# Will this change to a Trainium2 kernel pass its check?

The kernel runs 3 model parts in a row (mamba780, stable3, mt5d) on the 8 cores of one Trainium2 chip. It is written with Tile and Bass and kept as a source tree under src/, which a build step joins into one file. The check builds it, runs it in the instruction-level simulator with the race detector on, and compares the outputs with a reference. The source before the change passes.

## The change

~~~diff
--- a/src/common/stream.py
+++ b/src/common/stream.py
@@ -43,6 +43,8 @@
                     sync.wait_ge(sem, seen[sem.num])
                 seen[sem.num] = seen.get(sem.num, 0) + 16
                 sync.dma_start(out=dst, in_=src, max_dma_last_dim=LONGEST).then_inc(sem, 16)
+    def yielding(self):
+        self.depth = SHALLOW
     def hold(self, tile):
         sync = self.core.nc.sync
         sync.keepalive_nop([sync.lower_ap(tile[:])])
--- a/src/mamba780/outproj.py
+++ b/src/mamba780/outproj.py
@@ -40,7 +40,7 @@
         self.exchange.send(y[:])
         return y0
     def store(self):
-        pool, y0 = self.core.nc.gpsimd, self.y0
-        pool.dma_start(out=self.core.outs[0][:, :], in_=y0[:, : c.D])
-        pool.tensor_copy(y0[:, c.D :], y0[:, : c.TWICE])
+        nc, y0 = self.core.nc, self.y0
+        nc.sync.dma_start(out=self.core.outs[0][:, :], in_=y0[:, : c.D])
+        nc.gpsimd.tensor_copy(y0[:, c.D :], y0[:, : c.TWICE])
 
--- a/src/mt5d/layer.py
+++ b/src/mt5d/layer.py
@@ -1,14 +1,18 @@
 from src.common.exchange import Exchange
 from src.common.types import BF, CORES, F32, P
+from src.common.warm import Warmer
 from src.mt5d import attention, mlp, norm, output
 from src.mt5d import config as c
 from src.mt5d.blocks import SLOTS
 def cross_half(core, w, x, keys, values, heads):
     columns = norm.Columns(core, w, x, 1, 7, "t_hc")
     queries = attention.Queries(core, columns.gained, w.w["cq"], SLOTS, 1, "t_cqps")
+    warm = Warmer(core, 0, "cross")
+    warm.run(4, 128)
     queries.run(3)
     root = columns.root()
     heads.place(lambda: queries.run(SLOTS.count - 3), root)
+    warm.run(4, 128)
     def scores(g, i):
         cols = slice(i * c.PIECE, (i + 1) * c.PIECE)
         return [(heads.block(g, s), keys[:, SLOTS.per_group * g + s, cols]) for s in range(SLOTS.per_group)]
@@ -27,18 +31,17 @@
     core.nc.gpsimd.memset(hidden[:, n:], 0.0)
     rows = core.arena.over("t_wqkv", [c.T, CORES, c.COLS], BF, name="t_everyy")
     by_sender = hidden[:, :n].rearrange("p (r f) -> p r f", r=CORES)
-    exchange = Exchange(core, every_h[:], every_r[:], every_x[:], by_sender, rows[:], far.buffer()[:])
+    exchange = Exchange(core, every_h[:], every_r[:], every_x[:], by_sender, far.buffer()[:], rows[:])
     columns = norm.Columns(core, w, x, 2, 1, "t_hm")
     exchange.send(columns.gained[:].rearrange("p j q -> p (j q)"))
     exchange.send(columns.root()[:])
     exchange.send(x[:].rearrange("p j q -> p (j q)"))
-    hid = mlp.hidden(core, w, every_h, every_r)
-    exchange.send(hid[:].rearrange("p m t -> p (m t)"))
+    far.part()
+    exchange.send(mlp.hidden(core, w, every_h, every_r)[:].rearrange("p m t -> p (m t)"))
     residual = output.residual(core, w, every_x)
     far.part()
+    exchange.send(far.own()[:])
     exchange.send(mlp.down(core, w, hidden, residual)[:])
-    far.part()
-    exchange.send(far.own()[:])
     core.nc.sync.dma_start(out=core.outs[2][:, :], in_=rows[:].rearrange("t r f -> t (r f)"))
     far.store()
 
--- a/src/mt5d/memory.py
+++ b/src/mt5d/memory.py
@@ -1,5 +1,5 @@
 from src.common.matmul import chain
-from src.common.transpose import transpose_blocks
+from src.common.transpose import transpose
 from src.common.types import BF, P
 from src.mt5d import config as c
 def transposed(core, w):
@@ -7,7 +7,8 @@
     out = w.region.tile([P, c.KD, c.MEM], BF, name="t_memt")
     for m in range(c.MB):
         ps = core.arena.bank(2 + m % 2, [P, c.KD, P], BF, name=f"t_memps{m}")
-        transpose_blocks(core, ps, w.mem[:, m, :], range(c.KD))
+        for j in range(c.KD):
+            transpose(core, ps[:, j, :], w.mem[:, m, j :: c.KD])
         (nc.vector.tensor_copy if m % 2 else nc.scalar.copy)(out[:, :, m * P : (m + 1) * P], ps[:])
     return out
 def keys(core, w, memt):
--- a/src/mt5d/plan.py
+++ b/src/mt5d/plan.py
@@ -31,7 +31,7 @@
         load = self.core.stream.load
         for n in ("ck", "cv"):
             w = self.w[n] = self.region.tile([P, c.KD, c.SLOT], BF, name="t_w" + n)
-            load(w, (w[:], stream.rows_by_block(self._dram(n), P)))
+            load(w, (w[:].rearrange("p j c -> p (j c)"), self._dram(n).rearrange("(p j) c -> p (j c)", p=P)))
     def load_o(self, half):
         if half == 0:
             self.o = stream.Pieces(self.core, self.region, c.KD, c.KD // 2, c.D, "t_wo")
--- a/src/schedule.py
+++ b/src/schedule.py
@@ -1,5 +1,4 @@
 from src.common.consts import Consts
-from src.common.stream import SHALLOW
 from src.common.warm import Warmer
 from src.handover import Handover
 from src.mamba780 import layer as mamba
@@ -81,7 +80,7 @@
     mix.pairs(0, 8, 4, cached)
     sc.chunk()
     cached.load_last()
-    stream.depth = SHALLOW
+    stream.yielding()
     out.load_near()
     sm.row_parts(2, sc.out)
     mix.pairs(8, 8, 6, cached)
@@ -98,7 +97,6 @@
     t.load_memory_weights()
     t.load_o(0)
     t.load_o(1)
-    t.load_cq()
     mix.group_total(2)
     mix.begin(new, new_token.v)
     mix.fold(0, 24)
@@ -112,22 +110,24 @@
     mixes = handover.mixes(mix.finish(40, 48))
     mask = mt5_self.causal(core, t)
     h_self, h_cross = Heads(core, t, PAIRS, "t_qself"), Heads(core, t, SLOTS, "t_qcross")
-    Warmer(core, 7, "mixes").run(12)
+    Warmer(core, 7, "mixes").run(20)
     x2 = handover.near(out, y0)
     memt = mt5_memory.transposed(core, t)
     far = oproj.Far(core, s, mixes, out, y0, x2)
+    stream.hold(x2)
+    t.load_cq()
+    out.load_far()
     h, root, x0 = mt5_norm.first(core, t, x2)
     rows = handover.qkv(mt5_self.project(core, t, h, root))
     handover.source(mt5_memory.keys(core, t, memt), mt5_memory.values(core, t, memt))
     stream.hold(handover.keys)
     t.load_co()
-    out.load_far()
     t.load_gate_up()
     t.load_down()
+    m_out.store()
+    far.store_near()
     Warmer(core, 7, "qkv").run(6)
     xs = mt5_self.run(core, t, rows, x0, mask, h_self)
     xc = mt5.cross_half(core, t, xs, handover.keys, handover.values, h_cross)
-    m_out.store()
-    far.store_near()
     mt5.mlp_half(core, t, xc, far)
 
--- a/src/stable3/oproj.py
+++ b/src/stable3/oproj.py
@@ -34,7 +34,7 @@
         self.every = self.w.late.tile([c.B, CORES, c.FAR], BF, name="s_rest")
         return self.every
     def store_near(self):
-        self.core.nc.gpsimd.dma_start(out=self.core.outs[1][:, : c.X2], in_=self.x2[:].rearrange("p r f -> p (r f)"))
+        self.core.nc.sync.dma_start(out=self.core.outs[1][:, : c.X2], in_=self.x2[:].rearrange("p r f -> p (r f)"))
     def store(self):
         self.core.nc.sync.dma_start(out=self.core.outs[1][:, c.X2 :], in_=self.every[:].rearrange("p r f -> p (r f)"))
 
~~~

## Review

The diff reorders src/schedule.py: load_cq and out.load_far move around stream.hold(x2), and m_out.store and far.store_near move ahead of mt5_self.run. In what order does the unchanged schedule call the loads, holds, exchanges and stores around those hunks?

~~~text
$ cat -n src/schedule.py | sed -n '56,134p'
56	    new_token.turn_queries()
57	    qkv.project(h, folded, 1, range(6))
58	    turned = new_token.queries()
59	    qkv.project(h, folded, 1, range(6, 12))
60	    spread = scores.spread_queries(core, s, tab, turned, kt)
61	    new_token.keys_and_values()
62	    out = stable_plan.Output(core)
63	    sc, sm = scores.CacheScores(core, s, kt, spread), softmax.Softmax(core, s)
64	    mix = values.Mix(core, s, tab, sm.p)
65	    sc.chunk()
66	    sc.chunk()
67	    own = new_token.own_scores()
68	    sm.row_parts(0, sc.out)
69	    kt.pump(7, "avavava", kt.BESIDE)
70	    sm.row_maximum(0, own, 2)
71	    sc.chunk()
72	    sc.chunk()
73	    sm.exponents(0, sc.out, 2)
74	    sm.row_parts(1, sc.out)
75	    kt.pump(CHUNK, "vavav", kt.BESIDE)
76	    sm.row_maximum(1, own, 2)
77	    sc.chunk()
78	    sm.exponents(1, sc.out, 2)
79	    kt.pump(CHUNK, "vavav", kt.BESIDE)
80	    mix.group_total(0)
81	    mix.pairs(0, 8, 4, cached)
82	    sc.chunk()
83	    cached.load_last()
84	    stream.depth = SHALLOW
85	    out.load_near()
86	    sm.row_parts(2, sc.out)
87	    mix.pairs(8, 8, 6, cached)
88	    sm.row_maximum(2, own, 2)
89	    handover = Handover(core, s)
90	    sm.exponents(2, sc.out, 2)
91	    new = sm.new_weights(own)
92	    mix.group_total(1)
93	    mix.pairs(16, 8, 3, cached)
94	    mix.pairs(24, 8, 4, cached)
95	    t = mt5_plan.Weights(core, t_gains, handover.mem_side)
96	    t.load_memory()
97	    t.load_qkv()
98	    t.load_memory_weights()
99	    t.load_o(0)
100	    t.load_o(1)
101	    t.load_cq()
102	    mix.group_total(2)
103	    mix.begin(new, new_token.v)
104	    mix.fold(0, 24)
105	    mix.pairs(32, 8, 6, cached)
106	    mix.fold(24, 40)
107	    mix.finish(0, 40)
108	    mix.pairs(40, 4, 3, cached)
109	    mix.fold(40, 44)
110	    mix.pairs(44, 4, 4, cached)
111	    mix.fold(44, 48)
112	    mixes = handover.mixes(mix.finish(40, 48))
113	    mask = mt5_self.causal(core, t)
114	    h_self, h_cross = Heads(core, t, PAIRS, "t_qself"), Heads(core, t, SLOTS, "t_qcross")
115	    Warmer(core, 7, "mixes").run(12)
116	    x2 = handover.near(out, y0)
117	    memt = mt5_memory.transposed(core, t)
118	    far = oproj.Far(core, s, mixes, out, y0, x2)
119	    h, root, x0 = mt5_norm.first(core, t, x2)
120	    rows = handover.qkv(mt5_self.project(core, t, h, root))
121	    handover.source(mt5_memory.keys(core, t, memt), mt5_memory.values(core, t, memt))
122	    stream.hold(handover.keys)
123	    t.load_co()
124	    out.load_far()
125	    t.load_gate_up()
126	    t.load_down()
127	    Warmer(core, 7, "qkv").run(6)
128	    xs = mt5_self.run(core, t, rows, x0, mask, h_self)
129	    xc = mt5.cross_half(core, t, xs, handover.keys, handover.values, h_cross)
130	    m_out.store()
131	    far.store_near()
132	    mt5.mlp_half(core, t, xc, far)
~~~

The schedule lines show load_cq at line 101, hold(handover.keys) at 122, out.load_far at 124 and the stores after cross_half at 130-131. The diff adds stream.yielding beside hold in src/common/stream.py. How does load queue, count, wait and hold, and is SHALLOW defined there?

~~~text
$ cat -n src/common/stream.py | sed -n '1,80p'
1	from concourse import bass
2	from src.common.types import BF, BYTES, P
3	DEPTH = 12
4	SHALLOW = 5
5	PIECE = 170_000
6	LONGEST = 2560
7	def rows_by_block(src, width):
8	    return src.rearrange("(j p) c -> p j c", p=width)
9	def columns(src, core, first, step, width):
10	    return src[:, bass.ds(core.sync_pid * step + first, width)]
11	def small(core, dst, src, engine="scalar"):
12	    return getattr(core.nc, engine).dma_start(out=dst, in_=src)
13	def pieces(dst, src):
14	    size = dst.shape[0] * BYTES[dst.dtype]
15	    for n in dst.shape[1:]:
16	        size *= n
17	    blocks = dst.shape[1] if len(dst.shape) > 2 else 1
18	    parts = min(blocks, -(-size // PIECE))
19	    if parts == 1:
20	        return [(dst, src)]
21	    rows = [slice(blocks * i // parts, blocks * (i + 1) // parts) for i in range(parts)]
22	    return [(dst[:, r, :], src[:, r, :]) for r in rows]
23	class Stream:
24	    def __init__(self, core):
25	        self.core = core
26	        self.sems = [core.tc.alloc_semaphore(f"stream{i}") for i in range(DEPTH)]
27	        self.next, self.depth = 0, DEPTH
28	    def load(self, tile, *loads):
29	        todo = [piece for dst, src in loads for piece in pieces(dst, src)]
30	        done, count = {}, {}
31	        for _ in todo:
32	            sem = self.sems[self.next % self.depth]
33	            self.next += 1
34	            count[sem.num] = count.get(sem.num, 0) + 16
35	            done[sem.num] = sem
36	        values = {(sem, count[num]): [tile] for num, sem in done.items()}
37	        sync, seen = self.core.nc.sync, {}
38	        with self.core.tc.tile_critical(done=values):
39	            first = self.next - len(todo)
40	            for i, (dst, src) in enumerate(todo):
41	                sem = self.sems[(first + i) % self.depth]
42	                if seen.get(sem.num):
43	                    sync.wait_ge(sem, seen[sem.num])
44	                seen[sem.num] = seen.get(sem.num, 0) + 16
45	                sync.dma_start(out=dst, in_=src, max_dma_last_dim=LONGEST).then_inc(sem, 16)
46	    def hold(self, tile):
47	        sync = self.core.nc.sync
48	        sync.keepalive_nop([sync.lower_ap(tile[:])])
49	class Pieces:
50	    def __init__(self, core, region, blocks, per_tile, cols, name):
51	        self.core, self.per_tile = core, per_tile
52	        self.tiles = [region.tile([P, per_tile, cols], BF, name=f"{name}{i}") for i in range(blocks // per_tile)]
53	    def load(self, src, first=0, last=None, beside=None):
54	        for i, tile in list(enumerate(self.tiles))[first:last]:
55	            rows = rows_by_block(src[i * self.per_tile * P : (i + 1) * self.per_tile * P, :], P)
56	            if beside:
57	                small(self.core, tile[:], rows, beside)
58	            else:
59	                self.core.stream.load(tile, (tile[:], rows))
60	    def block(self, k, first, last):
61	        return self.tiles[k // self.per_tile][:, k % self.per_tile, first:last]
~~~

The lines showed that load takes one semaphore count of 16 per piece, and that SHALLOW is 5 in that file, so yielding sets the same depth as line 84. The diff flattens the ck and cv loads in src/mt5d/plan.py. What does _dram give, and where do the mt5d tiles lie?

~~~text
$ cat -n src/mt5d/plan.py | sed -n '1,80p'
1	from src.common import stream, vectors
2	from src.common.types import BF, CORES, F32, P
3	from src.mt5d import config as c
4	class Gains:
5	    def __init__(self, core):
6	        self.rows = core.consts.keep.tile([3 * c.KD, P], BF, name="t_rows")
7	        for i, n in enumerate(("g_a", "g_c", "g_m")):
8	            stream.small(core, self.rows[i * c.KD : (i + 1) * c.KD, :], vectors.rows_of(core.ins["mt5d_" + n]), "gpsimd")
9	    def columns(self, core):
10	        ps = vectors.columns(core, self.rows, 1, "t_rowps")
11	        outs = [core.consts.keep.tile([P, 3, c.KD], dtype, name=n) for dtype, n in ((BF, "t_gains"), (F32, "t_gains32"))]
12	        for out in outs:
13	            core.nc.vector.tensor_copy(out[:].rearrange("p i j -> p (i j)"), ps[:])
14	        return outs
15	class Weights:
16	    def __init__(self, core, gains, mem_side):
17	        self.core = core
18	        self.region, self.mem_side = core.arena.region("tw"), mem_side
19	        self.acts = core.arena.region("l3")
20	        self.w = {}
21	        self.gains, self.gains32 = gains
22	    def load_qkv(self):
23	        w = self.w["qkv"] = self.region.tile([P, 3, c.KD, c.COLS], BF, name="t_wqkv")
24	        parts = [(w[:, i, :, :], stream.rows_by_block(self._dram(n), P)) for i, n in enumerate("qkv")]
25	        self.core.stream.load(w, *parts)
26	    def load_memory(self):
27	        load = self.core.stream.load
28	        self.mem = self.region.tile([P, c.MB, c.D], BF, name="t_mem")
29	        load(self.mem, (self.mem[:], self.core.ins["mt5d_mem"].rearrange("(p m) d -> p m d", m=c.MB)))
30	    def load_memory_weights(self):
31	        load = self.core.stream.load
32	        for n in ("ck", "cv"):
33	            w = self.w[n] = self.region.tile([P, c.KD, c.SLOT], BF, name="t_w" + n)
34	            load(w, (w[:], stream.rows_by_block(self._dram(n), P)))
35	    def load_o(self, half):
36	        if half == 0:
37	            self.o = stream.Pieces(self.core, self.region, c.KD, c.KD // 2, c.D, "t_wo")
38	        self.o.load(self._dram("o"), first=half, last=half + 1)
39	    def load_co(self):
40	        w = self.w["co"] = self.region.tile([c.SLOT, CORES * c.D], BF, name="t_wco")
41	        self.core.stream.load(w, (w[:].rearrange("p (j c) -> p j c", j=CORES), stream.rows_by_block(self._dram("co"), c.SLOT)))
42	    def load_cq(self):
43	        size = c.KD * c.D
44	        w = self.w["cq"] = self.region.tile([P, size + c.PAD], BF, name="t_wcq")
45	        self.core.nc.gpsimd.memset(w[:, size:], 0.0)
46	        self.core.stream.load(w, (w[:, :size].rearrange("p (j c) -> p j c", j=c.KD), stream.rows_by_block(self._dram("cq"), P)))
47	    def load_gate_up(self):
48	        load = self.core.stream.load
49	        for n in ("gate", "up"):
50	            w = self.w[n] = self.region.tile([P, c.KD, c.HID], BF, name="t_w" + n)
51	            load(w, (w[:], stream.rows_by_block(self._dram(n), P)))
52	    def load_down(self):
53	        load = self.core.stream.load
54	        w = self.w["down"] = self.region.tile([P, CORES * c.HB, c.COLS], BF, name="t_wdown")
55	        load(w, (w[:], stream.rows_by_block(self._dram("down"), P)))
56	    def _dram(self, n):
57	        return self.core.ins["mt5d_w_" + n][:, :]
~~~

The lines showed ck and cv come from whole DRAM inputs, and that the tiles of class Weights in plan.py come from region tw in call order, so moving load_cq shifts offsets. Named hazards: region tw order, the new Warmer in bank 0, exchange order, load_far before s_rest users, and sync order of stores. How does src/common/arena.py place regions, over-tiles and banks?

~~~text
$ cat -n src/common/arena.py | sed -n '1,80p'
1	from src.common.types import BF, BYTES, F32
2	BANK = 2048
3	SBUF_PLAN = {
4	    "kt": (0, 71_680),
5	    "vc": (71_680, 51_200),
6	    "vlast": (0, 10_240),
7	    "l1": (71_680, 51_200),
8	    "wqkv": (122_880, 38_496),
9	    "so": (122_880, 20_480),
10	    "l2b": (143_360, 17_920),
11	    "mw": (161_376, 33_952),
12	    "l2": (161_376, 33_952),
13	    "keep": (195_328, 17_248),
14	    "tw": (10_240, 61_440),
15	    "tm": (71_680, 51_200),
16	    "l3": (161_376, 33_952),
17	}
18	def size_of(shape, dtype):
19	    need = BYTES[dtype]
20	    for n in shape[1:]:
21	        need *= n
22	    return -(-need // 32) * 32
23	class Region:
24	    def __init__(self, arena, name):
25	        self.arena, self.name = arena, name
26	        self.at, self.size = SBUF_PLAN[name]
27	        self.end = self.at + self.size
28	    def tile(self, shape, dtype=BF, name=None):
29	        need = size_of(shape, dtype)
30	        assert self.at + need <= self.end, f"region {self.name} is full at {name}: {need} > {self.end - self.at}"
31	        offset, self.at = self.at, self.at + need
32	        return self.arena.place(offset, shape, dtype, name)
33	class Arena:
34	    def __init__(self, sbuf, psum):
35	        self.sbuf, self.psum = sbuf, psum
36	        self.places = {}
37	    def region(self, name):
38	        return Region(self, name)
39	    def place(self, offset, shape, dtype, name):
40	        self.places[name] = (offset, size_of(shape, dtype))
41	        return self.sbuf.tile(list(shape), dtype, offset=offset, name=name)
42	    def over(self, old, shape, dtype=BF, name=None):
43	        at, size = self.places[old]
44	        assert size_of(shape, dtype) <= size, f"{name} does not fit over {old}"
45	        return self.place(at, shape, dtype, name)
46	    def bank(self, first, shape, dtype=F32, name=None):
47	        return self.psum.tile(list(shape), dtype, offset=first * BANK, name=name)
~~~

The lines showed fixed offsets: tw spans 61440 bytes from 10240, over reuses an old tile's place, and bank puts a PSUM tile at first times 2048 in a shared pool. The diff edits src/stable3/oproj.py; the unchanged schedule passes mixes, y0 and x2 to Far (line 118). Which tiles, banks and engines do part, own, buffer and the stores use?

~~~text
$ cat -n src/stable3/oproj.py | sed -n '1,45p'
1	from concourse import bass
2	from src.common.matmul import chain
3	from src.common.types import BF, CORES, P
4	from src.stable3 import config as c
5	def residual(core, x, first, width):
6	    return core.consts.shift[:], x[:, bass.ds(core.pid * width + first, width)]
7	def head(every, h):
8	    first = h // c.HEADS * c.HEADS * c.B + h % c.HEADS
9	    return every[:, first : first + c.HEADS * (P - 1) + 1 : c.HEADS]
10	def near(core, w, every, out, x):
11	    ps = core.arena.bank(5, [P, c.NEAR], name="s_nearps")
12	    pairs = [residual(core, x, 0, c.NEAR)]
13	    chain(core.nc, ps[:], pairs + [(head(every, h), out.near[:, h, :]) for h in range(c.D // c.E)])
14	    own = w.late.tile([c.B, c.NEAR], BF, name="s_ynear")
15	    core.nc.vector.tensor_copy(own[:], ps[: c.B, :])
16	    return own
17	class Far:
18	    def __init__(self, core, w, every, out, x, x2):
19	        self.core, self.w, self.mixes, self.out, self.x, self.x2 = core, w, every, out, x, x2
20	        self.done, self.heads = 0, c.D // c.E
21	    def part(self):
22	        if self.done == 0:
23	            self.ps = self.core.arena.bank(0, [P, c.FAR], name="s_farps")
24	            lhsT, rhs = residual(self.core, self.x, c.X2, c.FAR)
25	            self.core.nc.tensor.matmul(self.ps[:], lhsT=lhsT, rhs=rhs, start=True, stop=False)
26	        for h in range(self.done, self.done + self.heads // 2):
27	            self.core.nc.tensor.matmul(self.ps[:], lhsT=head(self.mixes, h), rhs=self.out.far[h * 2 // self.heads][:, h % (self.heads // 2), :], start=False, stop=h == self.heads - 1)
28	        self.done += self.heads // 2
29	    def own(self):
30	        own = self.w.late.tile([c.B, c.FAR], BF, name="s_yfar")
31	        self.core.nc.vector.tensor_copy(own[:], self.ps[: c.B, :])
32	        return own
33	    def buffer(self):
34	        self.every = self.w.late.tile([c.B, CORES, c.FAR], BF, name="s_rest")
35	        return self.every
36	    def store_near(self):
37	        self.core.nc.gpsimd.dma_start(out=self.core.outs[1][:, : c.X2], in_=self.x2[:].rearrange("p r f -> p (r f)"))
38	    def store(self):
39	        self.core.nc.sync.dma_start(out=self.core.outs[1][:, c.X2 :], in_=self.every[:].rearrange("p r f -> p (r f)"))
~~~

The lines showed Far.part opening s_farps in bank 0 and holding it across both halves until own copies it, while the diff now starts part before mlp.hidden and puts a Warmer in bank 0. Which tiles take which PSUM bank, and which tiles lie over others, in all of src?

~~~text
$ grep -rnE '\.bank\(|arena\.over\(|Warmer\(|def run\(self|Pieces\(|far_side|late = |late\.tile|depth' src
src/stable3/norm.py:28:        ps = core.arena.bank(bank, [P, blocks, P], BF, name=f"s_xt{bank}")
src/stable3/values.py:8:        nc, t, parts = core.nc, w.late.tile, len(c.PARTS)
src/stable3/values.py:12:        self.total = core.arena.bank(5, [P, c.HEADS, c.B], name="s_lps")
src/stable3/values.py:14:        self.folded = core.arena.over("s_qspread", [P, c.PAIRS, parts, c.HEADS], BF, name="s_pv")
src/stable3/values.py:21:        core, nc, t, parts = self.core, self.core.nc, self.w.late.tile, len(c.PARTS)
src/stable3/values.py:30:        self.sums = core.arena.bank(0, [P, c.PAIRS, 2, c.HEADS], name="s_ops")
src/stable3/values.py:37:        ps = core.arena.bank(bank, [P, count, parts, c.HEADS], name=f"s_pvps{first}")
src/stable3/tables.py:23:        ps = core.arena.bank(1, [P, c.BLOCKS, c.E], BF, name="s_tableps")
src/stable3/plan.py:11:        self.late = core.arena.region("l2b")
src/stable3/fold.py:39:        ps = self.core.arena.bank(PAIRS[self.turn % 2], [P, 2, 512], name=f"s_foldps{k}")
src/stable3/scores.py:12:        ps = core.arena.bank(3 - k % 2, [P, c.HEADS, c.PAIRS, 2], name=f"s_qsps{k}")
src/stable3/scores.py:31:            self.ps = self.core.arena.bank((2, 6, 7)[bank], [P, PAIRS_A_BANK, c.COMBOS, c.HEADS], name=f"s_sps{bank}")
src/stable3/softmax.py:21:        ps = self.core.arena.bank(bank, [c.B, c.HEADS, c.SHI], name=f"s_maxps{g}")
src/stable3/softmax.py:29:        ps = core.arena.bank(bank, [P, GROUP], BF, name=f"s_maxrow{g}")
src/stable3/qkv.py:31:        ps = self.core.arena.bank(2, [c.E, c.HEADS, c.B], BF, name="s_qtps")
src/stable3/oproj.py:11:    ps = core.arena.bank(5, [P, c.NEAR], name="s_nearps")
src/stable3/oproj.py:14:    own = w.late.tile([c.B, c.NEAR], BF, name="s_ynear")
src/stable3/oproj.py:23:            self.ps = self.core.arena.bank(0, [P, c.FAR], name="s_farps")
src/stable3/oproj.py:30:        own = self.w.late.tile([c.B, c.FAR], BF, name="s_yfar")
src/stable3/oproj.py:34:        self.every = self.w.late.tile([c.B, CORES, c.FAR], BF, name="s_rest")
src/stable3/keys.py:24:        return self.core.arena.bank(b, [P, PER_BANK, P], BF, name=f"s_kt{self.done}bank{b}")
src/handover.py:11:        self.every = w.late.tile([s.E, self.size + s.PAD], BF, name="s_every")
src/mamba780/mix.py:7:    ps = core.arena.bank(6, [P, c.T], name="m_linkps")
src/mamba780/mix.py:14:    ps = core.arena.bank(2, [P, c.VB, P], BF, name="m_valps")
src/mamba780/mix.py:25:    ps = core.arena.bank(3, [P, c.VB, c.T], name="m_mixps")
src/mamba780/mix.py:43:    total = core.arena.bank(2, [P, 1], name="m_sqps")
src/mamba780/inproj.py:10:        ps = a.bank(bank, [P, count, c.T], BF, name=f"m_xt{bank}")
src/mamba780/inproj.py:25:    ps = a.bank(6, [P, c.T], F32, name="m_rps")
src/mamba780/inproj.py:33:        self.ps = core.arena.bank(bank, [P, blocks, c.T], F32, name=name)
src/mamba780/inproj.py:35:    def run(self, count=c.KD):
src/mamba780/layer.py:9:    warm = Warmer(core, 0, "front")
src/mamba780/decay.py:8:    ps = core.arena.bank(6, [P, c.HEADS], F32, name="m_dtps")
src/mamba780/decay.py:23:    ps = a.bank(6, [P, c.HEADS], F32, name="m_runps")
src/mamba780/decay.py:29:        ps = a.bank(bank, [P, len(heads), c.T], F32, name=f"m_runb{bank}")
src/mamba780/plan.py:13:        self.w_u = stream.Pieces(core, mw, c.KD, 4, c.VAL, "m_wu")
src/mamba780/plan.py:14:        self.w_pg = stream.Pieces(core, mw, c.KD, 6, c.PG, "m_wpg")
src/mamba780/plan.py:15:        self.w_z = stream.Pieces(core, mw, c.KD, 4, c.VAL, "m_wz")
src/mamba780/vectors.py:23:        ps = core.arena.bank(7, [P, c.HEADS, c.KD], BF, name="m_wdtps")
src/mamba780/conv.py:24:    ps = core.arena.bank(bank, [P, len(blocks), c.T], name=f"m_conv{bank}")
src/mamba780/outproj.py:20:            ps = core.arena.bank(4 + b, [P, PER_BANK], name=f"m_yps{b}")
(73 lines in all)
~~~

The result stopped at 40 of 73 lines; it gave s_farps bank 0 and Far's tiles in region l2b, but not the mt5d and common banks. Which banks, Queries banks and over-tiles does src/mt5d name, and where are exchange sends issued there?

~~~text
$ grep -rnE '\.bank\(|\.over\(|Queries\(|Columns\(|\.send\(|bank=|, [0-7], "t_|chain\(|first\(|banks' src/mt5d
src/mt5d/selfattn.py:21:    ps = core.arena.bank(4, [c.T, 3, c.COLS], name="t_qkvps")
src/mt5d/selfattn.py:22:    chain(nc, ps[:], [(h[:, j, :], w.w["qkv"][:, :, j, :]) for j in range(c.KD)])
src/mt5d/selfattn.py:29:    banks = [core.arena.bank(5 + i, [P, c.KD, c.T], BF, name=f"t_qktps{i}") for i in range(2)]
src/mt5d/selfattn.py:32:            transpose(core, banks[i][:, m, :], qk[:, i, m * P : (m + 1) * P])
src/mt5d/selfattn.py:33:    heads.place(lambda: banks[0][:, :, bass.ds(core.pid * c.MINE, c.MINE)])
src/mt5d/selfattn.py:35:    nc.vector.tensor_copy(keys[:], banks[1][:])
src/mt5d/selfattn.py:40:    return attention.add_projection(core, w, x, mixed, weight, PAIRS, 6, "t_x1")
src/mt5d/norm.py:6:def first(core, w, x2):
src/mt5d/norm.py:9:    raw = core.arena.bank(6, [P, c.KD, c.T], BF, name="t_xtps")
src/mt5d/norm.py:30:        core, ps = self.core, self.core.arena.bank(self.bank, [P, c.MINE], name=self.name + "ps")
src/mt5d/output.py:6:    by_block = core.arena.over("t_wcq", [P, c.KD, CORES, c.MINE], F32, name="t_everyxj")
src/mt5d/output.py:8:    ps = core.arena.bank(0, [c.T, c.D], name="t_xps")
src/mt5d/layer.py:7:    columns = norm.Columns(core, w, x, 1, 7, "t_hc")
src/mt5d/layer.py:8:    queries = attention.Queries(core, columns.gained, w.w["cq"], SLOTS, 1, "t_cqps")
src/mt5d/layer.py:20:    return attention.add_projection(core, w, x, mixed, weight, SLOTS, 3, "t_x2")
src/mt5d/layer.py:28:    rows = core.arena.over("t_wqkv", [c.T, CORES, c.COLS], BF, name="t_everyy")
src/mt5d/layer.py:31:    columns = norm.Columns(core, w, x, 2, 1, "t_hm")
src/mt5d/layer.py:32:    exchange.send(columns.gained[:].rearrange("p j q -> p (j q)"))
src/mt5d/layer.py:33:    exchange.send(columns.root()[:])
src/mt5d/layer.py:34:    exchange.send(x[:].rearrange("p j q -> p (j q)"))
src/mt5d/layer.py:36:    exchange.send(hid[:].rearrange("p m t -> p (m t)"))
src/mt5d/layer.py:39:    exchange.send(mlp.down(core, w, hidden, residual)[:])
src/mt5d/layer.py:41:    exchange.send(far.own()[:])
src/mt5d/mlp.py:8:        ps = parts[n] = core.arena.bank(bank, [P, c.HB, c.T], name="t_ps" + n)
src/mt5d/mlp.py:11:            chain(nc, dst, [(w.w[n][:, j, m * P : (m + 1) * P], every[:, :, j * c.MINE : (j + 1) * c.MINE]) for j in range(c.KD)])
src/mt5d/mlp.py:23:    ps = core.arena.bank(6, [P, c.COLS], name="t_yps")
src/mt5d/mlp.py:24:    chain(nc, ps[:], [(every[:, k * c.T : k * c.T + P], w.w["down"][:, k, :]) for k in range(CORES * c.HB)])
src/mt5d/plan.py:10:        ps = vectors.columns(core, self.rows, 1, "t_rowps")
src/mt5d/memory.py:9:        ps = core.arena.bank(2 + m % 2, [P, c.KD, P], BF, name=f"t_memps{m}")
src/mt5d/memory.py:17:        ps = core.arena.bank(3 + i, [c.SLOT, c.PIECE], name=f"t_ckps{i}")
src/mt5d/memory.py:18:        chain(nc, ps[:], [(w.w["ck"][:, j, :], memt[:, j, cols]) for j in range(c.KD)])
src/mt5d/memory.py:23:    ps = core.arena.bank(2, [P, c.MB, c.SLOT], name="t_cvps")
src/mt5d/memory.py:25:        chain(nc, ps[:, m, :], [(memt[:, j, m * P : (m + 1) * P], w.w["cv"][:, j, :]) for j in range(c.KD)])
src/mt5d/attention.py:9:        self.ps = core.arena.bank(bank, [P, blocks.count, c.MINE], name=name)
src/mt5d/attention.py:19:    def __init__(self, core, w, heads, parts, size, banks, name):
src/mt5d/attention.py:21:        self.score_banks, self.tp_bank, self.out_bank, *self.sum_bank = banks
src/mt5d/attention.py:29:            ps = core.arena.bank(self.score_banks[g], [c.ROWS, self.pieces, 512 if self.pieces > 1 else width], name=f"{name}s{g}")
src/mt5d/attention.py:31:                chain(nc, ps[:, i, :width], scores(g, i))
src/mt5d/attention.py:34:        out_ps = core.arena.bank(self.out_bank, [P, blocks.count, 2 * c.MINE], name=name + "o")
src/mt5d/attention.py:37:            tp = core.arena.bank(self.tp_bank + g, [size, parts, c.ROWS], BF, name=f"{name}tp{g}")
(45 lines in all)
~~~

The result showed t_xps in bank 0 at src/mt5d/output.py:8, the same bank as s_farps, which the diff now opens before output.residual and fills again after it. It also showed t_everyxj over t_wcq at line 6. What does residual compute in bank 0, and who reads t_xps?

~~~text
$ cat -n src/mt5d/output.py | sed -n '1,30p'
1	from concourse import bass
2	from src.common.transpose import transpose
3	from src.common.types import CORES, F32, P
4	from src.mt5d import config as c
5	def residual(core, w, every):
6	    by_block = core.arena.over("t_wcq", [P, c.KD, CORES, c.MINE], F32, name="t_everyxj")
7	    core.nc.gpsimd.tensor_copy(by_block[:], every[:].rearrange("p r (j q) -> p j r q", q=c.MINE))
8	    ps = core.arena.bank(0, [c.T, c.D], name="t_xps")
9	    for j in range(c.KD):
10	        transpose(core, ps[:, j * P : (j + 1) * P], by_block[:, j, :, :].rearrange("p r q -> p (r q)"))
11	    out = w.acts.tile([c.T, c.COLS], F32, name="t_xrows")
12	    core.nc.vector.tensor_copy(out[:], ps[:, bass.ds(core.pid * c.COLS, c.COLS)])
13	    return out
~~~

The lines showed residual transposing every block into t_xps in bank 0, then a vector copy at line 12; under the diff this falls between the two halves of s_farps. What decides whether Tile makes t_xps wait for s_farps or drops s_farps: how does lib/concourse treat a tile at the offset of an earlier one?

~~~text
$ grep -rnE 'overlap|released|use.after|[Dd]eadlock|stale|offset: ?(int|Optional)' lib/concourse/tile.py
(library or docs, not printed)
~~~

The result did not yet decide the slot rule. What do the docs say on a tile placed at an explicit offset over an earlier live tile, and on its release?

~~~text
$ grep -rnE 'explicit offset|same offset|offset=.*tile|overlapping (tile|slot|address|range|byte)|last (use|access|reader)|SlotState|stale tile|TileRelease|after (its|the) release|released tile' docs
(library or docs, not printed)
~~~

The result pointed to docs/trainium-docs/programming-models/02-tile.md lines 48 to 61: tiles with explicit offsets may overlap and Tile adds waits before a first write. For s_farps and t_xps, does that wait cover accesses of the earlier tile issued after the later tile, and what happens to such accesses?

~~~text
$ cat -n docs/trainium-docs/programming-models/02-tile.md | sed -n '44,66p'
(library or docs, not printed)
~~~

The page says an overlapping tile's first write waits for the last use of the earlier-written tile, so t_xps waits for far.own while the second part lies behind it. Still open: whether the Warmer bank 0 use, its run arguments and the transpose import stop the build earlier. What do src/common's definitions accept?

~~~text
$ grep -rnE 'def (run|transpose|transpose_blocks|chain|send|__init__)|\.bank\(|tensor\.(matmul|transpose)|keepalive|start=' src/common
src/common/transpose.py:1:def transpose(core, out, in_):
src/common/transpose.py:4:    return core.nc.tensor.transpose(out, in_, ident[:n, :n])
src/common/transpose.py:5:def transpose_blocks(core, out, src, blocks):
src/common/warm.py:4:    def __init__(self, core, bank, name):
src/common/warm.py:6:        self.out = core.arena.bank(bank, [P, COLS], F32, name="warm_" + name)
src/common/warm.py:7:    def run(self, times, cols=COLS):
src/common/warm.py:10:            self.core.nc.tensor.matmul(self.out[:, :cols], lhsT=zeros[:, :P], rhs=zeros[:, :cols], start=True, stop=True)
src/common/warm.py:13:        pe.keepalive_nop([pe.lower_ap(tile)])
src/common/arena.py:24:    def __init__(self, arena, name):
src/common/arena.py:34:    def __init__(self, sbuf, psum):
src/common/stream.py:24:    def __init__(self, core):
src/common/stream.py:48:        sync.keepalive_nop([sync.lower_ap(tile[:])])
src/common/stream.py:50:    def __init__(self, core, region, blocks, per_tile, cols, name):
src/common/consts.py:6:    def __init__(self, core):
src/common/vectors.py:7:    ps = core.arena.bank(bank, [P, n + n % 2], BF, name=name)
src/common/vectors.py:11:    ps = core.arena.bank(bank, [partitions, row.shape[1]], name=name)
src/common/vectors.py:12:    core.nc.tensor.matmul(ps[:], lhsT=core.consts.ones[:1, :partitions], rhs=row[:], start=True, stop=True)
src/common/matmul.py:2:    def __init__(self, nc, total):
src/common/matmul.py:6:        return self.nc.tensor.matmul(out, lhsT=lhsT, rhs=rhs, start=first, stop=self.done == self.total, skip_group_check=True)
src/common/matmul.py:7:def chain(nc, out, pairs):
src/common/matmul.py:9:        nc.tensor.matmul(out, lhsT=lhsT, rhs=rhs, start=i == 0, stop=i == len(pairs) - 1)
src/common/exchange.py:6:    def __init__(self, core, *outs, stream=None):
src/common/exchange.py:11:    def send(self, *sources, patterns=None, alone=False):
src/common/norms.py:11:    nc.tensor.matmul(out_psum, lhsT=core.consts.ones32[:n, : out_psum.shape[0]], rhs=diag, start=True, stop=True)
~~~

The result showed that Warmer.run takes times and cols, that transpose takes core, out and in_, and that warm matmuls use start and stop both true, so no signature refuses the new calls. No line showed exchange counts or the region tw tenants in full; those stay open. Does the bank 0 cycle stop the build, as the lines at output.py:8 and oproj.py:23 suggest?

## Verdict

1. The diff calls far.part before mlp.hidden, then output.residual, then far.part again. Before, the first part came after residual. 2. src/stable3/oproj.py:23 opens s_farps in bank 0. Its first matmul has start=True; the second half adds to the same tile with start=False (line 27), and own copies it at line 31. 3. src/mt5d/output.py:8 opens t_xps in bank 0 as well; arena.py:46-47 gives both the same PSUM offset. The transposes at line 10 write it and line 12 reads it. 4. Before, t_xps had its last use ahead of s_farps. Now its first write must wait for the last use of the earlier-written s_farps, the rule in the Tile page. That use is far.own, which needs the second half, issued on the tensor engine behind those transposes. Each waits for the other, so the scheduler likely reports a deadlock. 5. Closed: yielding sets the depth that schedule.py:84 set (stream.py:4); buffer and rows are swapped both in Exchange and in the sends; ck and cv rows p*KD+j match columns j::KD; Warmer.run accepts its arguments (warm.py:7). 6. Open: load_cq's new place in region tw, the sync order behind hold(x2), the earlier stores, the exchange counts and the cross Warmer's bank 0 use against the attention banks. None undoes the cycle in step 4, which weighs most.

Forecast: deadlock.

## The check

~~~text
tile_stack_mamba780_stable3_mt5d.py: 45 modules, 1783 lines
E   concourse.bass_interp.DeadlockException: Deadlock detected!
E   Tile t_xps_3075 (needed by I-3076, InstMatmult from src/common/transpose.py:4) is waiting for a slot of tag 'offset=0 bytes=4096 bufs=1 align_bytes=32' of pool 'banks' (bufs=1); live tiles on the bytes of that tag's free slots: s_farps_3020.
E   If tiles on the same bytes must be live at the same time, give one of them other bytes, for example with offset= or a larger ring window.
Core 0 deadlocked waiting for tile slot t_xps_3075 (space=PSUM, bytes=524288, tag=Some("offset=0 bytes=4096 bufs=1 align_bytes=32_banks_98")) in I-3076
(cores stuck: [0]; every core's waits and its program are in check.log)
1 failed
~~~

## Finding the cause

The check stopped on the bank 0 cycle: t_xps, 4096 bytes and so banks 0 and 1, waits while s_farps is live. Moving s_farps to a bank unused during mlp_half keeps the early part. The grep of src/mt5d gave mlp.py banks at lines 8 and 23; which banks do gate and up take?

~~~text
$ cat -n src/mt5d/mlp.py | sed -n '1,30p'
1	from src.common.matmul import chain
2	from src.common.types import ACT, ALU, BF, CORES, F32, P
3	from src.mt5d import config as c
4	def hidden(core, w, every, root):
5	    nc, t = core.nc, w.acts.tile
6	    parts = {}
7	    for bank, n in ((4, "gate"), (5, "up")):
8	        ps = parts[n] = core.arena.bank(bank, [P, c.HB, c.T], name="t_ps" + n)
9	        for m in range(c.HB):
10	            dst = ps[:, m, :].rearrange("p (r q) -> p r q", q=c.MINE)
11	            chain(nc, dst, [(w.w[n][:, j, m * P : (m + 1) * P], every[:, :, j * c.MINE : (j + 1) * c.MINE]) for j in range(c.KD)])
12	    spread = root[:].rearrange("p r q -> p (r q)").unsqueeze(1).to_broadcast([P, c.HB, c.T])
13	    scaled = {}
14	    for n in ("gate", "up"):
15	        scaled[n] = t([P, c.HB, c.T], F32, name="t_" + n)
16	        nc.vector.tensor_tensor(scaled[n][:], parts[n][:], spread, op=ALU.mult)
17	    nc.scalar.activation(scaled["gate"][:], scaled["gate"][:], ACT.Gelu_apprx_tanh)
18	    out = t([P, c.HB, c.T], BF, name="t_hid")
19	    nc.vector.tensor_tensor(out[:], scaled["gate"][:], scaled["up"][:], op=ALU.mult)
20	    return out
21	def down(core, w, every, residual):
22	    nc, t = core.nc, w.acts.tile
23	    ps = core.arena.bank(6, [P, c.COLS], name="t_yps")
24	    chain(nc, ps[:], [(every[:, k * c.T : k * c.T + P], w.w["down"][:, k, :]) for k in range(CORES * c.HB)])
25	    y = t([c.T, c.COLS], BF, name="t_y")
26	    nc.vector.tensor_tensor(y[:], ps[: c.T, :], residual[:], op=ALU.add)
27	    return y
~~~

The earlier grep of src/mt5d showed norm.Columns taking a bank argument, 1 for t_hm and 7 for t_hc, with a PSUM tile at line 30 of src/mt5d/norm.py. Which banks does Columns hold during mlp_half, and who reads them?

~~~text
$ cat -n src/mt5d/norm.py | sed -n '1,45p'
1	from concourse import bass
2	from src.common import norms
3	from src.common.transpose import transpose_blocks
4	from src.common.types import ACT, ALU, BF, F32, P
5	from src.mt5d import config as c
6	def first(core, w, x2):
7	    nc, t = core.nc, w.acts.tile
8	    flat = x2[:].rearrange("p r f -> p (r f)")
9	    raw = core.arena.bank(6, [P, c.KD, c.T], BF, name="t_xtps")
10	    transpose_blocks(core, raw, flat, range(c.KD))
11	    total, r = t([c.T, 1], F32, name="t_ss"), t([c.T, 1], F32, name="t_r")
12	    junk = t([c.T, c.D], BF, name="t_junk")
13	    norms.square_sum(core, total[:], flat, junk[:])
14	    norms.inv_root(core, r[:], total[:], c.D, c.EPS)
15	    h = t([P, c.KD, c.T], BF, name="t_h")
16	    for j in range(c.KD):
17	        nc.vector.tensor_scalar(h[:, j, :], raw[:, j, :], w.gains32[:, 0, j : j + 1], None, op0=ALU.mult)
18	    x = t([P, c.KD, c.MINE], F32, name="t_x0")
19	    nc.vector.tensor_copy(x[:], raw[:, :, bass.ds(core.pid * c.MINE, c.MINE)])
20	    return h, r, x
21	class Columns:
22	    def __init__(self, core, w, x, i, bank, name):
23	        nc, t = core.nc, w.acts.tile
24	        self.core, self.w, self.bank, self.name = core, w, bank, name
25	        self.gained, self.squares = t([P, c.KD, c.MINE], BF, name=name), t([P, c.KD, c.MINE], BF, name=name + "sq")
26	        gain = w.gains[:, i, :].unsqueeze(2).to_broadcast([P, c.KD, c.MINE])
27	        nc.vector.tensor_tensor(self.gained[:], x[:], gain, op=ALU.mult)
28	        nc.scalar.activation(self.squares[:], x[:], ACT.Square)
29	    def root(self):
30	        core, ps = self.core, self.core.arena.bank(self.bank, [P, c.MINE], name=self.name + "ps")
31	        for j in range(c.KD):
32	            core.nc.tensor.matmul(ps[:], lhsT=core.consts.ones[:], rhs=self.squares[:, j, :], start=j == 0, stop=j == c.KD - 1)
33	        r = self.w.acts.tile([P, c.MINE], F32, name=self.name + "r")
34	        norms.inv_root(core, r[:], ps[:], c.D, c.EPS)
35	        return r
~~~

The diff shows mlp_half and cross_half of src/mt5d/layer.py in part. Which tiles, exchange buffers and sends does the changed file now hold in full, and which banks do the attention calls there pass?

~~~text
$ cat -n src/mt5d/layer.py | sed -n '1,50p'
1	from src.common.exchange import Exchange
2	from src.common.types import BF, CORES, F32, P
3	from src.common.warm import Warmer
4	from src.mt5d import attention, mlp, norm, output
5	from src.mt5d import config as c
6	from src.mt5d.blocks import SLOTS
7	def cross_half(core, w, x, keys, values, heads):
8	    columns = norm.Columns(core, w, x, 1, 7, "t_hc")
9	    queries = attention.Queries(core, columns.gained, w.w["cq"], SLOTS, 1, "t_cqps")
10	    warm = Warmer(core, 0, "cross")
11	    warm.run(4, 128)
12	    queries.run(3)
13	    root = columns.root()
14	    heads.place(lambda: queries.run(SLOTS.count - 3), root)
15	    warm.run(4, 128)
16	    def scores(g, i):
17	        cols = slice(i * c.PIECE, (i + 1) * c.PIECE)
18	        return [(heads.block(g, s), keys[:, SLOTS.per_group * g + s, cols]) for s in range(SLOTS.per_group)]
19	    def value(i, b):
20	        first = b * c.MB * c.SLOT + i * c.SLOT
21	        return values[:, first : first + P]
22	    mixed = attention.Attention(core, w, heads, c.MB, P, ((3, 5), 1, 7, 0), "t_ca").run(scores, value)
23	    weight = lambda j, m: w.w["co"][:, j * c.D + m * P : j * c.D + (m + 1) * P]
24	    return attention.add_projection(core, w, x, mixed, weight, SLOTS, 3, "t_x2")
25	def mlp_half(core, w, x, far):
26	    t, n = w.acts.tile, CORES * c.HB * c.T
27	    every_h = t([P, CORES, c.KD * c.MINE], BF, name="t_everyh")
28	    every_r = t([P, CORES, c.MINE], F32, name="t_everyr")
29	    every_x = t([P, CORES, c.KD * c.MINE], F32, name="t_everyx")
30	    hidden = t([P, n + c.PAD], BF, name="t_everyhid")
31	    core.nc.gpsimd.memset(hidden[:, n:], 0.0)
32	    rows = core.arena.over("t_wqkv", [c.T, CORES, c.COLS], BF, name="t_everyy")
33	    by_sender = hidden[:, :n].rearrange("p (r f) -> p r f", r=CORES)
34	    exchange = Exchange(core, every_h[:], every_r[:], every_x[:], by_sender, far.buffer()[:], rows[:])
35	    columns = norm.Columns(core, w, x, 2, 1, "t_hm")
36	    exchange.send(columns.gained[:].rearrange("p j q -> p (j q)"))
37	    exchange.send(columns.root()[:])
38	    exchange.send(x[:].rearrange("p j q -> p (j q)"))
39	    far.part()
40	    exchange.send(mlp.hidden(core, w, every_h, every_r)[:].rearrange("p m t -> p (m t)"))
41	    residual = output.residual(core, w, every_x)
42	    far.part()
43	    exchange.send(far.own()[:])
44	    exchange.send(mlp.down(core, w, hidden, residual)[:])
45	    core.nc.sync.dma_start(out=core.outs[2][:, :], in_=rows[:].rearrange("t r f -> t (r f)"))
46	    far.store()
~~~

The lines showed gate and up in banks 4 and 5, t_yps in 6, t_hmps in 1, t_xps in 0 and 1, and the cross Attention given the bank arguments 3, 5, 1, 7 and 0, with its transposes at tp_bank + g and so also in bank 2; banks 2, 3 and 7 are not named inside mlp_half. What do Exchange sends and waits in src/common/exchange.py require of the reordered buffers?

~~~text
$ cat -n src/common/exchange.py | sed -n '1,50p'
1	from src.common.types import CORES
2	GROUP = [list(range(CORES))]
3	TO_ALL = "R p f -> S p R f"
4	BY_RECEIVER = "R p (S f) -> S p R f"
5	class Exchange:
6	    def __init__(self, core, *outs, stream=None):
7	        self.outs = outs
8	        self.scope = core.tc.collective(replica_groups=GROUP, shared_outs=list(outs), sems=len(outs), stream=stream)
9	        self.cc = self.scope.__enter__()
10	        self.sent = 0
11	    def send(self, *sources, patterns=None, alone=False):
12	        cc, first = self.cc, self.sent
13	        self.sent += len(sources)
14	        outs, sems = self.outs[first : self.sent], cc.sems[first : self.sent]
15	        patterns = patterns or [TO_ALL] * len(sources)
16	        incs = []
17	        for dst, src, sem, pattern in zip(outs, sources, sems, patterns):
18	            form = {"rearrange" if pattern == BY_RECEIVER else "repeat": pattern}
19	            incs.append(cc.remote_dma_broadcast_einops(dst, src, remote_sem=sem, **form))
20	        for dst, sem, inc in zip(outs, sems, incs):
21	            cc.wait_inc(sem, inc, acquire=[dst], block_collective=alone)
22	        if self.sent == len(self.outs):
23	            self.scope.__exit__(None, None, None)
24	def gather(core, dst, src, pattern=TO_ALL, stream=None):
25	    Exchange(core, dst, stream=stream).send(src, patterns=[pattern])
~~~

The schedule calls out.load_far, which the diff moves ahead of the qkv exchange; the earlier grep showed src/stable3/plan.py placing late in region l2b. Where do the far tiles of Output lie?

~~~text
$ cat -n src/stable3/plan.py | sed -n '1,70p'
1	from src.common import stream, vectors
2	from src.common.types import BF, F32, P
3	from src.common.vectors import rows_of
4	from src.stable3 import config as c
5	CHUNK = 16
6	class Weights:
7	    def __init__(self, core):
8	        self.core, self.width = core, 3 * c.COLS
9	        region = core.arena.region("wqkv")
10	        self.small = core.arena.region("l2")
11	        self.late = core.arena.region("l2b")
12	        self.tiles, self.at = [], {}
13	        for i, (first, count) in enumerate(c.TILES):
14	            blocks = list(range(first, first + count))
15	            blocks += [k + c.KX for k in blocks if k + c.KX < c.KD]
16	            self.at.update({k: (i, n) for n, k in enumerate(blocks)})
17	            size = len(blocks) * self.width
18	            t = region.tile([P, size + 8], BF, name=f"s_wqkv{i}")
19	            core.nc.vector.memset(t[:, size:], 0.0)
20	            self.tiles.append(t)
21	    def load(self, i):
22	        t, (first, count) = self.tiles[i], c.TILES[i]
23	        parts = []
24	        for j, n in enumerate("qkv"):
25	            src = self.core.ins["stable3_w_" + n]
26	            for at, start in ((0, first),) + (((count, first + c.KX),) if first + c.KX < c.KD else ()):
27	                rows = stream.rows_by_block(src[start * P : (start + count) * P, :], P)
28	                dst = t[:, at * self.width : (at + count) * self.width].rearrange("p (k c) -> p k c", k=count)
29	                parts.append((dst[:, :, j * c.COLS : (j + 1) * c.COLS], rows))
30	        self.core.stream.load(t, *parts)
31	    def blocks_of(self, tile):
32	        return [k for k, (i, _) in self.at.items() if i == tile]
33	    def columns(self, k, first, last):
34	        tile, n = self.at[k]
35	        return self.tiles[tile][:, n * self.width + first : n * self.width + last]
36	    def load_small(self, core):
37	        ins, small = core.ins, core.consts.keep
38	        self.rows = small.tile([2 * c.KD, P], BF, name="s_rows")
39	        for i, n in enumerate(("g_a", "b_a")):
40	            stream.small(core, self.rows[i * c.KD : (i + 1) * c.KD, :], rows_of(ins["stable3_" + n]), "gpsimd")
41	        self.angle_row = small.tile([1, 2 * c.HALF], BF, name="s_anglerow")
42	        for i, n in enumerate(("cos", "sin")):
43	            stream.small(core, self.angle_row[:, i * c.HALF : (i + 1) * c.HALF], ins["stable3_" + n][:, :], "gpsimd")
44	    def small_vectors(self, core):
45	        nc, t = core.nc, core.consts.keep.tile
46	        ps = vectors.columns(core, self.rows, 1, "s_rowps")
47	        self.gains, self.gains32 = t([P, 2, c.KD], BF, name="s_gains"), t([P, 2, c.KD], F32, name="s_gains32")
48	        for tile in (self.gains, self.gains32):
49	            nc.vector.tensor_copy(tile[:].rearrange("p i k -> p (i k)"), ps[:])
50	        ps = vectors.on_all_partitions(core, self.angle_row, c.B, 1, "s_angleps")
51	        self.angles = t([c.B, 2, c.HALF], F32, name="s_angles")
52	        nc.vector.tensor_copy(self.angles[:].rearrange("b i e -> b (i e)"), ps[:])
53	def cache_view(cache, first, count):
54	    return cache[first : first + count].rearrange("b h (p s) e -> (h p) b (s e)", s=c.SLO)
55	SLOT = CHUNK * c.SLO * c.E * 2
56	class Keys:
57	    def __init__(self, core):
58	        self.core, self.at = core, core.arena.region("kt").at
59	        self.raw = []
60	        for i in range(c.B // CHUNK):
61	            t = core.arena.place(self.at + (i + 1) * SLOT, [P, CHUNK, c.SLO * c.E], BF, f"s_kin{i}")
62	            self.raw.append(t)
63	    def load(self, i):
64	        t = self.raw[i]
65	        self.core.stream.load(t, (t[:], cache_view(self.core.ins["stable3_k_past"], i * CHUNK, CHUNK)))
66	    def transposed_chunk(self, i):
67	        return self.core.arena.place(self.at + i * SLOT, [P, CHUNK // 2 * c.BLOCKS, P], BF, f"s_kt{i}")
68	class Values:
69	    def __init__(self, core):
70	        self.core, self.pairs = core, {}
~~~

The diff holds x2, which src/schedule.py takes from handover.near, before cq and far are loaded. Which tiles and exchanges does src/handover.py set up for x2, qkv and keys, and in which regions?

~~~text
$ cat -n src/handover.py | sed -n '1,70p'
1	from src.common.exchange import Exchange
2	from src.common.types import BF, CORES, P
3	from src.mt5d import config as t
4	from src.stable3 import config as s
5	from src.stable3 import oproj
6	class Handover:
7	    def __init__(self, core, w):
8	        self.core, self.w = core, w
9	        keep = core.consts.keep
10	        self.size = CORES * s.HEADS * s.B
11	        self.every = w.late.tile([s.E, self.size + s.PAD], BF, name="s_every")
12	        core.nc.vector.memset(self.every[:, self.size :], 0.0)
13	        self.x2 = keep.tile([s.B, CORES, s.NEAR], BF, name="x2")
14	        self.t_qk = keep.tile([t.T, 2, CORES, t.COLS], BF, name="t_qk")
15	        self.t_v = keep.tile([t.T, CORES, t.COLS], BF, name="t_v")
16	        tm = self.mem_side = core.arena.region("tm")
17	        self.keys = tm.tile([t.SLOT, CORES, t.MEM], BF, name="t_ck")
18	        size = self.value_size = CORES * t.MB * t.SLOT
19	        self.values = tm.tile([P, size + t.PAD], BF, name="t_cv")
20	        core.nc.gpsimd.memset(self.values[:, size:], 0.0)
21	        values = self.values[:, :size].rearrange("p (r f) -> p r f", r=CORES)
22	        mixes = self.every[:, : self.size].rearrange("e (r f) -> e r f", r=CORES)
23	        self.exchange = Exchange(core, mixes, self.x2[:], self.t_qk[:], self.t_v[:], self.keys[:], values)
24	    def mixes(self, own):
25	        self.exchange.send(own[:].rearrange("e b n -> e (b n)"))
26	        return self.every
27	    def near(self, out, x):
28	        own = oproj.near(self.core, self.w, self.every, out, x)
29	        self.exchange.send(own[:])
30	        return self.x2
31	    def qkv(self, own):
32	        self.exchange.send(own[:, :2, :], patterns=["R p n f -> S p n R f"])
33	        self.exchange.send(own[:, 2, :], alone=True)
34	        return self.t_qk[:].rearrange("p n r f -> p n (r f)"), self.t_v[:].rearrange("p r f -> p (r f)")
35	    def source(self, keys, values):
36	        self.exchange.send(keys[:])
37	        self.exchange.send(values[:].rearrange("p m f -> p (m f)"))
~~~

Exchange takes buffers in send order, which the swapped far.buffer and rows match. The Output lines were not among those shown, so far's tile places stay open. In mlp_half the lines read name banks 0, 1, 4, 5 and 6. Does s_farps in bank 2 free the scheduler of the cycle?

The message names t_xps, 4096 bytes at offset 0, waiting for a slot while s_farps is live on those bytes. The change put the first far.part at src/mt5d/layer.py:39, ahead of output.residual at line 41. That part opens s_farps in bank 0 (src/stable3/oproj.py:23), and it stays live until far.own at layer.py:43, after the second part at line 42. In between, residual opens t_xps in bank 0 (src/mt5d/output.py:8), and its transposes on the tensor engine wait for s_farps's last use, which stands behind them. In mlp_half the lines read name banks 0, 1, 4, 5 and 6, so bank 2 can hold s_farps while the early part stays where the change wants it.

~~~diff
--- a/src/stable3/oproj.py
+++ b/src/stable3/oproj.py
@@ -20,7 +20,7 @@
         self.done, self.heads = 0, c.D // c.E
     def part(self):
         if self.done == 0:
-            self.ps = self.core.arena.bank(0, [P, c.FAR], name="s_farps")
+            self.ps = self.core.arena.bank(2, [P, c.FAR], name="s_farps")
             lhsT, rhs = residual(self.core, self.x, c.X2, c.FAR)
             self.core.nc.tensor.matmul(self.ps[:], lhsT=lhsT, rhs=rhs, start=True, stop=False)
         for h in range(self.done, self.done + self.heads // 2):
~~~

The build likely no longer stops at t_xps, since s_farps and t_xps lie on different bytes. The check likely passes. The places of the far weights and of the moved cq weights were not fully read, so a later failure there stays possible.

~~~text
tile_stack_mamba780_stable3_mt5d.py: 45 modules, 1783 lines
Relative error of output 0 in the simulator: 4.538e-03
Relative error of output 1 in the simulator: 5.551e-03
Relative error of output 2 in the simulator: 8.191e-03
1 passed
~~~

## Why

The changed src/mt5d/layer.py calls far.part before mlp.hidden, so s_farps is written in PSUM bank 0 (src/stable3/oproj.py:23) before output.residual opens t_xps on the same bytes (src/mt5d/output.py:8). The second far.part and far.own, which still use s_farps, come after residual, so the tensor engine's transposes into t_xps wait for uses that stand behind them. Tile's scheduler stopped the build with t_xps waiting for a slot and s_farps live. Moving s_farps alone to bank 2, with the rest of the change left in place, passed. In these versions, the two tiles sharing bank 0 held when residual came before both halves of s_farps and failed when it stood between them, and that same order held with s_farps in bank 2.

Read before the verdict: src/schedule.py:56-134, src/common/stream.py:1-80, src/mt5d/plan.py:1-80, src/common/arena.py:1-80, src/stable3/oproj.py:1-45, src/mt5d/output.py:1-30, docs/trainium-docs/programming-models/02-tile.md:44-66.
